# Will this change to a Trainium2 kernel pass its check?

The kernel runs 3 model parts in a row (fastc, vitl, phimoe) on the 8 cores of one Trainium2 chip. It is written with Tile and Bass and kept as a source tree under src/, which a build step joins into one file. The check builds it, runs it in the instruction-level simulator with the race detector on, and compares the outputs with a reference. The source before the change passes.

## The change

~~~diff
--- a/src/schedule.py
+++ b/src/schedule.py
@@ -67,7 +67,7 @@
     stream.start(15, behind=(v.mix_got,))
     own = Own(m, v)
     with opened(m, [h.last_got[:, :, :]], 1, "last") as cc:
-        project(m, v, h)
+        project(m, v, h, own)
         last_to_all(m, h, cc)
     with opened(m, [h.shares[:, :, :]], 1) as cc:
         last_mlp(m, v, h, own)
--- a/src/vitl/last.py
+++ b/src/vitl/last.py
@@ -6,7 +6,6 @@
     nc, pe, act, dve, rows = m.nc, m.pe, m.act, m.dve, slice(LAST, LAST + ROWS)
     with section(m, "vl_last") as done:
         own.begin(done)
-        own.up(12)
         ps = [m.arena.bank(6)[:, ROWS * j : ROWS * j + ROWS] for j in range(4)]
         for j in range(4):
             for k in range(8):
--- a/src/vitl/mlp.py
+++ b/src/vitl/mlp.py
@@ -13,12 +13,13 @@
     def use(self, tick, *tensors):
         for t in tensors:
             self.used[tick[0], id(t)] = tick, t
-    def up(self, n):
+    def up(self, n, hT={}):
         m, v, nc = self.m, self.v, self.m.nc
         for t in range(self.t, self.t + n):
             b, w = self.banks.take(), v.up[t // 8]
             ps = m.arena.bank(b)[:, 0:128]
             for i, k in enumerate(in_turn(8)):
+                m.pe.wait(hT.get(k))
                 last = nc.tensor.matmul(ps, lhsT=w[:, k, t % 8 * 128 : t % 8 * 128 + 128], rhs=v.hT[:, k, :], start=i == 0, stop=i == 7)
             ready = m.pe.did(last)
             m.act.wait(ready)
--- a/src/vitl/project.py
+++ b/src/vitl/project.py
@@ -29,7 +29,7 @@
             last = nc.tensor.matmul(ps, lhsT=v.mixT[:, k, :], rhs=v.wo[:, k, cols], start=False, stop=n == 7)
         v.norm.part(m, 0, c, ps, pe.did(last))
     return x
-def project(m, v, h):
+def project(m, v, h, own):
     nc, pe, act, dve, s = m.nc, m.pe, m.act, m.dve, v.norm
     with section(m, "vl_project") as done:
         turner = Turner(m, done, v.mixT, 128)
@@ -42,15 +42,19 @@
         done.at(pe.now(), s.xn[0])
         done.at(act.now(), s.xn[0], v.shift, *s.own(), m.arena.pairs[2])
         ticks = turner.scaled(v.hT, 8, lambda k: v.cols("g_m", k), lambda k: v.cols("b_m", k))
-        keep_warm(m, 5)
+        done.at(ticks[3], v.cols.cols)
+        done.at(ticks[7], v.cols.cols)
+        keep_warm(m, 2)
         dve.wait(ticks[3], ticks[7])
         sent = dve.did(nc.vector.tensor_copy(out=h.last_send[:, :, :], in_=v.hT[:, :, LAST : LAST + ROWS]))
         done.at(sent, h.last_send)
         for ps, cols in x:
             dve.did(nc.vector.tensor_tensor(v.xb[:, cols], ps, v.b_down[:, cols], ALU.add))
-        done.pe = [m.const.ident, m.const.pick, m.arena.pairs[0]]
-        done.act = [v.mixT, v.cols.cols]
-        done.dve = [v.mixT, v.cols.cols, v.xb, v.b_down, v.shift, *s.own(), *s.xn, *m.arena.pairs[1:3]]
+        own.begin(done)
+        own.up(12, dict(enumerate(ticks)))
+        own.end()
+        done.pe = [m.const.ident, m.const.pick]
+        done.dve = [v.xb, v.b_down, v.shift, *s.own(), *s.xn, *m.arena.pairs[1:3]]
         done.pool = [s.rstd, s.mv, m.const.half]
 def last_to_all(m, h, cc):
     cc.from_core(m, 7, h.last_got[:, :, :], h.last_send[:, :, :])
~~~

## Review

Nothing has been printed yet beyond the change itself, which moves twelve up-projection tiles from last.py into project.py. This look is to find out what the full source of project.py does with banks, ticks and the done record.

~~~text
$ cat -n src/vitl/project.py | sed -n '1,65p'
1	from src.common.consts import add_row
2	from src.common.engines import section
3	from src.common.names import ALU
4	from src.common.norms import Turner, in_turn
5	from src.common.warm import keep_warm
6	from src.phimoe.config import LAST, ROWS
7	from src.vitl.config import EPS, SLOPE
8	def turn_bias(m, v):
9	    nc, dve, b = m.nc, m.dve, v.cols.at["b_up"]
10	    with section(m, "vl_bias") as done:
11	        both = v.cols.cols[:, b : b + 32].unsqueeze(1).to_broadcast([128, 2, 32])
12	        dve.wait(dve.did(nc.vector.tensor_scalar(v.up2[:, :, :], both, SLOPE, None, ALU.mult)))
13	        pid, twice = m.pid_dve, v.up2[:, :, :].rearrange("p a t -> p (a t)")
14	        for t, u, n in ((0, pid, 4), (4, (pid & 6) + ((pid + 1) & 1), 4), (8, (pid & 6) + 2, 24)):
15	            dve.did(nc.vector.tensor_copy(out=v.b_up[:, t : t + n], in_=twice[:, m.ds(u * 4, n)]))
16	        done.dve = [v.cols.cols, v.up2, v.b_up]
17	def add_mix(m, v, turner):
18	    nc, pe = m.nc, m.pe
19	    x = [(m.arena.bank(b)[:, 0:n], slice(c, c + n)) for b, c, n in ((4, 0, 512), (5, 512, 256), (2, 768, 256))]
20	    for ps, cols in x:
21	        add_row(m, ps, v.b_o[:, cols], 0, 128)
22	        y0 = slice(cols.start % 512, (cols.stop - 1) % 512 + 1)
23	        nc.tensor.matmul(ps, lhsT=m.const.ident[:, :], rhs=v.xr[:, y0], start=False, stop=False)
24	    turner.flip(lambda k: v.mix_got[:, k, :], 8)
25	    mixT = turner.plain(v.mixT[:, :, :], 8)
26	    for c, (ps, cols) in enumerate(x):
27	        for n, k in enumerate(in_turn(8)):
28	            pe.wait(mixT[k])
29	            last = nc.tensor.matmul(ps, lhsT=v.mixT[:, k, :], rhs=v.wo[:, k, cols], start=False, stop=n == 7)
30	        v.norm.part(m, 0, c, ps, pe.did(last))
31	    return x
32	def project(m, v, h):
33	    nc, pe, act, dve, s = m.nc, m.pe, m.act, m.dve, v.norm
34	    with section(m, "vl_project") as done:
35	        turner = Turner(m, done, v.mixT, 128)
36	        x = add_mix(m, v, turner)
37	        done.at(pe.now(), v.mix_got, v.b_o, v.xr, v.mixT, v.wo, *m.arena.pairs[1:3])
38	        ready = s.by_both(m, x, EPS, v.shift)
39	        keep_warm(m, 9)
40	        turner.home = v.hT
41	        turner.flip(lambda k: s.xn[0][:, 128 * k : 128 * k + 128], 8, ready)
42	        done.at(pe.now(), s.xn[0])
43	        done.at(act.now(), s.xn[0], v.shift, *s.own(), m.arena.pairs[2])
44	        ticks = turner.scaled(v.hT, 8, lambda k: v.cols("g_m", k), lambda k: v.cols("b_m", k))
45	        keep_warm(m, 5)
46	        dve.wait(ticks[3], ticks[7])
47	        sent = dve.did(nc.vector.tensor_copy(out=h.last_send[:, :, :], in_=v.hT[:, :, LAST : LAST + ROWS]))
48	        done.at(sent, h.last_send)
49	        for ps, cols in x:
50	            dve.did(nc.vector.tensor_tensor(v.xb[:, cols], ps, v.b_down[:, cols], ALU.add))
51	        done.pe = [m.const.ident, m.const.pick, m.arena.pairs[0]]
52	        done.act = [v.mixT, v.cols.cols]
53	        done.dve = [v.mixT, v.cols.cols, v.xb, v.b_down, v.shift, *s.own(), *s.xn, *m.arena.pairs[1:3]]
54	        done.pool = [s.rstd, s.mv, m.const.half]
55	def last_to_all(m, h, cc):
56	    cc.from_core(m, 7, h.last_got[:, :, :], h.last_send[:, :, :])
~~~

In the change, Own.up gains a per-chunk wait on hT. This look is to find out how Own begins, ends, takes banks and records its uses in mlp.py.

~~~text
$ cat -n src/vitl/mlp.py | sed -n '1,75p'
1	from src.common.engines import Banks, section
2	from src.common.names import ACT, ALU
3	from src.common.norms import in_turn
4	from src.vitl.config import PIECES, SLOPE
5	class Own:
6	    def __init__(self, m, v):
7	        self.m, self.v, self.t, self.piece, self.k = m, v, 0, 0, 0
8	    def begin(self, done):
9	        self.done, self.banks, self.made, self.used = done, Banks(self.m, (0, 1, 2, 3)), {}, {}
10	    def end(self):
11	        for tick, tensor in self.used.values():
12	            self.done.at(tick, tensor)
13	    def use(self, tick, *tensors):
14	        for t in tensors:
15	            self.used[tick[0], id(t)] = tick, t
16	    def up(self, n):
17	        m, v, nc = self.m, self.v, self.m.nc
18	        for t in range(self.t, self.t + n):
19	            b, w = self.banks.take(), v.up[t // 8]
20	            ps = m.arena.bank(b)[:, 0:128]
21	            for i, k in enumerate(in_turn(8)):
22	                last = nc.tensor.matmul(ps, lhsT=w[:, k, t % 8 * 128 : t % 8 * 128 + 128], rhs=v.hT[:, k, :], start=i == 0, stop=i == 7)
23	            ready = m.pe.did(last)
24	            m.act.wait(ready)
25	            self.made[t] = m.act.did(nc.scalar.activation(out=v.hid[t // 8][:, t % 8, :], in_=ps, func=ACT.Silu, scale=SLOPE, bias=v.b_up[:, t : t + 1]))
26	            self.banks.give(b, self.made[t])
27	            self.use(ready, w, v.hT, m.arena.pairs[b // 2])
28	            self.use(self.made[t], v.hid[t // 8], v.b_up, m.arena.pairs[b // 2])
29	        self.t += n
30	    def down(self, n):
31	        m, v, nc = self.m, self.v, self.m.nc
32	        for i in range(n):
33	            (first, width, b), k = PIECES[self.piece], self.k
34	            ps, pair = m.arena.bank(b)[:, 0:width], m.arena.pairs[b // 2]
35	            m.pe.wait(self.made.get(k), None if k else self.banks.free.get(b))
36	            last = nc.tensor.matmul(ps, lhsT=v.hid[k // 8][:, k % 8, :], rhs=v.down[k // 8][:, k % 8, first : first + width], start=k == 0, stop=k == 31)
37	            self.k = (k + 1) % 32
38	            if k % 8 == 7 or i == n - 1:
39	                ready = m.pe.did(last)
40	                self.use(ready, v.hid[k // 8], v.down[k // 8], pair)
41	            if k == 31:
42	                m.dve.wait(ready)
43	                y1 = v.y1[self.piece]
44	                made = m.dve.did(nc.vector.scalar_tensor_tensor(y1[:, :], ps, 1 / SLOPE, v.xb[:, first : first + width], ALU.mult, ALU.add))
45	                self.use(made, y1, v.xb, pair)
46	                self.piece += 1
47	def rest(m, v, own, n):
48	    with section(m, "vl_rest") as done:
49	        own.begin(done)
50	        own.down(n)
51	        own.end()
~~~

The two files show that Own.up takes banks 0 to 3 from Banks, reads v.up, v.hT and v.b_up, and writes v.hid; last.py used to open with it. Where are section, Banks, Turner, keep_warm, did and wait defined?

~~~text
$ grep -rnE 'def (section|did|wait|now|at|take|give|flip|scaled|plain|keep_warm|by_both|part|own|add_row|in_turn|start|opened|from_core|turn_bias)\b|class ' src
src/vitl/mlp.py:5:class Own:
src/vitl/project.py:8:def turn_bias(m, v):
src/vitl/state.py:8:class Vitl:
src/vitl/fold.py:3:class Fold:
src/common/warm.py:8:def keep_warm(m, n, bank=0):
src/common/arena.py:4:class Arena:
src/common/arena.py:10:    def at(self, name, shape, dtype):
src/common/engines.py:2:class Line:
src/common/engines.py:5:    def did(self, ins):
src/common/engines.py:9:    def wait(self, *ticks):
src/common/engines.py:17:    def now(self):
src/common/engines.py:19:class Done:
src/common/engines.py:22:    def at(self, tick, *tensors):
src/common/engines.py:26:def section(m, name):
src/common/engines.py:42:class Banks:
src/common/engines.py:45:    def take(self):
src/common/engines.py:50:    def give(self, b, tick):
src/common/stream.py:7:class Batch:
src/common/stream.py:17:class Stream:
src/common/stream.py:32:    def start(self, *slots, behind=()):
src/common/machine.py:7:class Machine:
src/common/consts.py:3:class Consts:
src/common/consts.py:25:def add_row(m, out, rows, j, n, first=True, last=False):
src/common/columns.py:2:class Columns:
src/common/attention.py:4:class Attention:
src/common/exchange.py:5:class Opened:
src/common/exchange.py:37:    def from_core(self, m, rank, out, src):
src/common/exchange.py:47:def opened(m, outs, sends, stream=None):
src/common/norms.py:2:class Norm:
src/common/norms.py:13:    def part(self, m, g, c, x, ready):
src/common/norms.py:27:    def by_both(self, m, x, eps, shift):
src/common/norms.py:47:    def own(self):
src/common/norms.py:49:def in_turn(tiles, alone=False):
src/common/norms.py:52:class Turner:
src/common/norms.py:56:    def flip(self, src, tiles, xn=None, first=6):
src/common/norms.py:72:    def plain(self, out, tiles, of=None):
src/common/norms.py:81:    def scaled(self, out, tiles, gain, bias, func=ACT.Identity, alone=False):
src/phimoe/state.py:7:class Phimoe:
src/phimoe/prepare.py:4:class Constants:
src/build.py:43:class Module:
(44 lines in all)
~~~

The lines so far do not show what section and done do on entry and exit. What do section, done.at, did, wait and Banks do in engines.py?

~~~text
$ cat -n src/common/engines.py | sed -n '1,80p'
1	from contextlib import contextmanager
2	class Line:
3	    def __init__(self, sem, engine):
4	        self.engine, self.sem, self.n, self.seen = engine, sem, 0, {}
5	    def did(self, ins):
6	        ins.then_inc(self.sem, 1)
7	        self.n += 1
8	        return self, self.n
9	    def wait(self, *ticks):
10	        for tick in ticks:
11	            if tick is None:
12	                continue
13	            line, n = tick
14	            if self.seen.get(line, 0) < n:
15	                self.engine.wait_ge(line.sem, n)
16	                self.seen[line] = n
17	    def now(self):
18	        return self, self.n
19	class Done:
20	    def __init__(self):
21	        self.pe, self.act, self.dve, self.pool, self.more = [], [], [], [], {}
22	    def at(self, tick, *tensors):
23	        line, n = tick
24	        self.more.setdefault((line.sem, n), []).extend(tensors)
25	@contextmanager
26	def section(m, name):
27	    lines = {"pe": m.pe, "act": m.act, "dve": m.dve, "pool": m.pool}
28	    for line in lines.values():
29	        line.n, line.seen = 0, {}
30	    done, table = Done(), {}
31	    with m.tc.tile_critical(name=name, done=table):
32	        yield done
33	        for key, line in lines.items():
34	            tensors = getattr(done, key)
35	            assert line.n > 0 or not tensors, (name, key)
36	            if line.n:
37	                table.setdefault((line.sem, line.n), []).extend(whole(t) for t in tensors)
38	        for key, tensors in done.more.items():
39	            table.setdefault(key, []).extend(whole(t) for t in tensors)
40	def whole(t):
41	    return t[(slice(None),) * len(t.shape)]
42	class Banks:
43	    def __init__(self, m, banks):
44	        self.m, self.banks, self.turn, self.free = m, banks, 0, {}
45	    def take(self):
46	        b = self.banks[self.turn % len(self.banks)]
47	        self.turn += 1
48	        self.m.pe.wait(self.free.get(b))
49	        return b
50	    def give(self, b, tick):
51	        self.free[b] = tick
~~~

Line 19 of project.py gives x banks 4, 5 and 2, while mlp.py line 9 gives Own banks 0 to 3 with an empty free record, so bank 2 is in question. How does Turner.scaled map ticks to ACT and DVE?

~~~text
$ cat -n src/common/norms.py | sed -n '81,110p'
81	    def scaled(self, out, tiles, gain, bias, func=ACT.Identity, alone=False):
82	        m, half, ticks, (first, flipped) = self.m, tiles // 2, [], self.flipped
83	        for i in range(2):
84	            by_act = i == 0 or alone or func != ACT.Identity
85	            line = m.act if by_act else m.dve
86	            line.wait(flipped[i])
87	            for j in range(half):
88	                k, src = i * half + j, self._bank(first + i, half)[:, j, 0 : self.rows]
89	                if by_act:
90	                    t = m.nc.scalar.activation(out=out[:, k, :], in_=src, func=func, scale=gain(k), bias=bias(k))
91	                else:
92	                    t = m.nc.vector.tensor_scalar(out[:, k, :], src, gain(k), bias(k), ALU.mult, ALU.add)
93	                ticks.append(line.did(t))
94	            self._read(first + i, ticks[-1])
95	        return ticks
~~~

Bank 2 is named by both x and Own, but the lines so far do not show what a bank is. How does arena.py place banks, pairs and SBUF tensors?

~~~text
$ cat -n src/common/arena.py | sed -n '1,60p'
1	from src.common.memory import FIXED_AT, PLAN, RING_AT, SLAB, SLOT, verify
2	from src.common.names import BF16, F32
3	BANK = 512
4	class Arena:
5	    def __init__(self, nc):
6	        self.nc, self.sizes = nc, {}
7	        self.base = (nc.sbuf_base + 31) // 32 * 32
8	        self.slab = nc.alloc_sbuf_tensor("slab", [128, SLAB // 4], F32)
9	        self.pairs = [nc.alloc_psum_tensor(f"banks{2 * i}{2 * i + 1}", [128, 2, BANK], F32) for i in range(4)]
10	    def at(self, name, shape, dtype):
11	        size = 4 if dtype == F32 else 2
12	        for n in shape[1:]:
13	            size *= n
14	        self.sizes[name] = size
15	        return self.nc.alloc_sbuf_tensor_at(name, shape, dtype, offset=self.base + PLAN[name][0])
16	    def on(self, name, shape, dtype, offset):
17	        assert RING_AT <= offset < FIXED_AT + SLOT
18	        return self.nc.alloc_sbuf_tensor_at(name, shape, dtype, offset=self.base + offset)
19	    def check(self):
20	        assert self.sizes.keys() == PLAN.keys(), self.sizes.keys() ^ PLAN.keys()
21	        verify(self.sizes)
22	    def bank(self, i):
23	        return self.pairs[i // 2][:, i % 2, :]
24	    def bank16(self, i):
25	        return self.bank(i).bitcast(BF16)
~~~

arena.py imports PLAN from memory.py and places SBUF tensors through it, while the moved tiles now write v.hid in project. Which tensors stand on which offsets in the earlier phases?

~~~text
$ cat -n src/common/memory.py | sed -n '1,78p'
1	STAGES = ("start", "ffn1", "heads", "attend", "conv", "ffn2", "out",
2	          "enter", "vattend", "keys", "project", "mlp",
3	          "pattend", "leave")
4	SLAB = 212_000
5	RING_AT, SLOT, RING = 61_440, 16_384, 8
6	FIXED_AT = RING_AT + RING * SLOT
7	PLAN = {
8	    "ident": (0, "start", "leave"),
9	    "minus": (256, "start", "keys"),
10	    "pick": (512, "start", "project"),
11	    "half": (1856, "start", "pattend"),
12	    "fc_early_rows": (2048, "start", "ffn1"),
13	    "fc_up_rows_f1": (6144, "start", "ffn1"),
14	    "fc_up_rows_f2": (7168, "start", "ffn1"),
15	    "fc_taps_rows": (3072, "start", "heads"),
16	    "fc_rows": (2432, "start", "heads"),
17	    "fc_bias_rows": (4096, "start", "ffn2"),
18	    "fc_angles": (9216, "start", "ffn1"),
19	    "fc_mix_got": (16000, "start", "conv"),
20	    "fc_n_stats": (18048, "start", "out"),
21	    "fc_n_mv": (18112, "start", "out"),
22	    "fc_n_rstd": (18144, "start", "out"),
23	    "fc_n_xn0": (18176, "start", "out"),
24	    "fc_n_xn1": (19200, "start", "out"),
25	    "fc_mask": (32704, "start", "conv"),
26	    "fc_xin0": (32768, "start", "ffn1"),
27	    "fc_xin1": (33792, "start", "ffn1"),
28	    "fc_rinv": (60896, "start", "attend"),
29	    "tops": (210976, "start", "vattend"),
30	    "fc_early_cols": (2304, "ffn1", "ffn1"),
31	    "fc_b_ups_f1": (2880, "ffn1", "ffn1"),
32	    "fc_b_ups_f2": (2944, "ffn1", "ffn2"),
33	    "fc_cols": (2688, "ffn1", "ffn2"),
34	    "fc_taps_cols": (3328, "ffn1", "heads"),
35	    "fc_trig": (8192, "ffn1", "ffn1"),
36	    "fc_x": (9856, "ffn1", "out"),
37	    "fc_hT": (20224, "ffn1", "ffn2"),
38	    "fc_diag": (21568, "ffn1", "conv"),
39	    "fc_trigT": (30784, "ffn1", "heads"),
40	    "fc_rot": (31424, "ffn1", "heads"),
41	    "fc_hid": (34816, "ffn1", "ffn1", "ffn2", "ffn2"),
42	    "fc_wqk": (40960, "ffn1", "heads"),
43	    "fc_qT": (53760, "ffn1", "attend"),
44	    "fc_kT": (56352, "ffn1", "attend"),
45	    "fc_V": (58912, "ffn1", "attend"),
46	    "fc_raw": (13952, "heads", "heads"),
47	    "fc_straight": (35328, "heads", "heads"),
48	    "fc_turned": (36608, "heads", "heads"),
49	    "fc_qk": (49152, "heads", "attend"),
50	    "fc_v0": (51712, "heads", "attend"),
51	    "fc_v1": (52736, "heads", "attend"),
52	    "fc_mix_send": (13952, "attend", "conv"),
53	    "fc_PT0": (32768, "attend", "attend"),
54	    "fc_PT1": (36224, "attend", "attend"),
55	    "fc_rest": (60256, "attend", "attend"),
56	    "fc_part": (60768, "attend", "attend"),
57	    "fc_bc_g_out": (6144, "conv", "out"),
58	    "fc_bc_b_out": (7168, "conv", "out"),
59	    "fc_gate": (32768, "conv", "conv"),
60	    "fc_u": (35456, "conv", "conv"),
61	    "vl_c_all0": (51200, "conv", "enter"),
62	    "vl_c_all1": (56320, "conv", "enter"),
63	    "vl_rows": (208896, "conv", "ffn2"),
64	    "vl_bv": (209984, "conv", "out"),
65	    "vl_gb16": (209408, "conv", "out"),
66	    "ph_rows": (210496, "conv", "keys"),
67	    "ph_flag": (209440, "conv", "mlp"),
68	    "vl_V": (13952, "ffn2", "vattend"),
69	    "vl_b_o": (25600, "ffn2", "project"),
70	    "fc_y00": (40960, "ffn2", "vattend"),
71	    "vl_qT": (43008, "ffn2", "vattend"),
72	    "vl_kT": (47104, "ffn2", "vattend"),
73	    "vl_cols": (209152, "ffn2", "project"),
74	    "vl_gain": (209920, "ffn2", "ffn2"),
75	    "vl_bv2": (210240, "ffn2", "enter"),
76	    "fc_cT0": (16064, "out", "enter"),
77	    "fc_cT1": (16704, "out", "enter"),
78	    "fc_y01": (41984, "out", "vattend"),
~~~

Lines 1 to 78 of memory.py do not show v.hid. Where does it stand in PLAN, which tensors on its offsets are declared live in phase project, and what does verify compare?

~~~text
$ cat -n src/common/memory.py | sed -n '79,158p'
79	    "vl_bias": (209952, "out", "enter"),
80	    "vl_c": (2048, "enter", "enter"),
81	    "vl_rinv": (209536, "enter", "vattend"),
82	    "vl_up2": (12288, "enter", "enter"),
83	    "ph_gb_rows": (27648, "enter", "keys"),
84	    "vl_b_up": (12544, "enter", "pattend"),
85	    "vl_PT0": (2048, "vattend", "vattend"),
86	    "vl_PT1": (6144, "vattend", "vattend"),
87	    "vl_mix_send": (18432, "vattend", "project"),
88	    "vl_mix_got": (20480, "vattend", "mlp"),
89	    "vl_xr": (24576, "enter", "project"),
90	    "vl_b_down": (35840, "vattend", "project"),
91	    "ph_cols": (210752, "keys", "pattend"),
92	    "ph_gb": (210784, "keys", "pattend"),
93	    "ph_own_rows": (211904, "keys", "leave"),
94	    "ident32": (210944, "keys", "pattend"),
95	    "ph_mask": (211456, "keys", "pattend"),
96	    "ph_tiles16": (211520, "keys", "keys"),
97	    "ph_rot": (211648, "keys", "pattend"),
98	    "ph_avg": (14912, "keys", "pattend"),
99	    "ph_ones": (15168, "keys", "pattend"),
100	    "vl_mixT": (22528, "project", "project"),
101	    "vl_xb": (31744, "project", "leave"),
102	    "vl_n_stats": (37888, "project", "project"),
103	    "vl_n_mv": (27648, "project", "project"),
104	    "vl_n_rstd": (27680, "project", "project"),
105	    "vl_shift": (27712, "project", "project"),
106	    "vl_n_xn0": (38016, "project", "project"),
107	    "vl_hT": (40096, "project", "pattend"),
108	    "ph_last_send": (59392, "project", "mlp"),
109	    "vl_down3": (43008, "keys", "leave"),
110	    "ph_last_got": (28672, "project", "mlp"),
111	    "vl_hid0": (2048, "mlp", "leave"),
112	    "vl_hid1": (4096, "mlp", "leave"),
113	    "vl_hid2": (6144, "mlp", "leave"),
114	    "vl_hid3": (8192, "mlp", "leave"),
115	    "ph_last_x": (59904, "mlp", "mlp"),
116	    "ph_last_hid": (60928, "mlp", "mlp"),
117	    "ph_share": (12800, "mlp", "pattend"),
118	    "ph_shares": (22528, "mlp", "pattend"),
119	    "ph_y1T": (29184, "pattend", "leave"),
120	    "vl_y10": (10240, "pattend", "leave"),
121	    "ph_xT": (15680, "pattend", "pattend"),
122	    "ph_c": (15936, "pattend", "pattend"),
123	    "ph_sq": (16448, "pattend", "pattend"),
124	    "ph_diag": (16704, "pattend", "pattend"),
125	    "ph_root": (13312, "keys", "pattend"),
126	    "ph_cn": (16768, "pattend", "pattend"),
127	    "ph_scaled": (17280, "pattend", "pattend"),
128	    "ph_hT": (18304, "pattend", "pattend"),
129	    "ph_raw": (18944, "pattend", "pattend"),
130	    "ph_qk": (19104, "pattend", "pattend"),
131	    "ph_vT": (19264, "pattend", "pattend"),
132	    "ph_v_new": (19296, "pattend", "pattend"),
133	    "ph_sT": (19552, "pattend", "pattend"),
134	    "ph_s_new": (20064, "pattend", "pattend"),
135	    "ph_P": (20128, "pattend", "pattend"),
136	    "ph_Pn": (21216, "pattend", "pattend"),
137	    "ph_PT": (21760, "pattend", "pattend"),
138	    "ph_PT_new": (22016, "pattend", "pattend"),
139	    "ph_stats": (22144, "pattend", "pattend"),
140	    "ph_mix": (22176, "pattend", "leave"),
141	    "ph_mix_all": (26624, "pattend", "leave"),
142	    "vl_y11": (10752, "pattend", "leave"),
143	    "vl_y12": (11264, "leave", "leave"),
144	    "vl_y13": (11776, "leave", "leave"),
145	    "vl_y14": (12032, "leave", "leave"),
146	    "ph_mixT": (13376, "leave", "leave"),
147	    "ph_y2": (14400, "leave", "leave"),
148	    "ph_y2_all": (22528, "leave", "leave"),
149	}
150	def verify(sizes):
151	    index = STAGES.index
152	    spans = [(name, at, at + sizes[name], index(held[i]), index(held[i + 1])) for name, (at, *held) in PLAN.items() for i in range(0, len(held), 2)]
153	    for i, (name, lo, hi, first, last) in enumerate(spans):
154	        assert hi <= RING_AT or lo >= FIXED_AT + SLOT and hi <= SLAB, name
155	        for other, lo2, hi2, first2, last2 in spans[i + 1 :]:
156	            apart = hi <= lo2 or hi2 <= lo or last < first2 or last2 < first
157	            assert apart, f"{name} and {other} want the same bytes at the same time"
~~~

The call in engines.py line 31 shows tile_critical taking a done table, but not its meaning. Which pages of docs describe the done table?

~~~text
$ grep -rnE 'done=|tile_critical' docs
(library or docs, not printed)
~~~

PLAN sets vl_PT0 on bytes 2048 up and ends it in vattend, two stages before project, so hid0 and hid1 meet no project tensor. What does 02-tile.md say of done and the entry wait?

~~~text
$ cat -n docs/trainium-docs/programming-models/02-tile.md | sed -n '118,166p'
(library or docs, not printed)
~~~

Bank 2 is read by the DVE add of project.py line 50 and written by Own.up without a wait that is visible so far. What do the docs say of the race detector and of PSUM in it?

~~~text
$ grep -rnE '[Rr]ace detect|race_detect|detect_race|happens-before|vector clock' docs
(library or docs, not printed)
~~~

The grep pointed to 02-psum.md lines 189 and 206; by 02-tile.md line 118 the instructions of one critical section get no waits from Tile against each other, while by line 153, with a done table, Tile still orders them behind prior uses of the tensors they touch. What exact rule for banks does 02-psum.md give there?

~~~text
$ cat -n docs/trainium-docs/memories/02-psum.md | sed -n '180,212p'
(library or docs, not printed)
~~~

02-psum.md has the detector flag unordered accesses of two engines to one bank and quadrant. Does the check report such a pair on bank 2?

## Verdict

1. The change moves up tiles 0 to 11 from vl_last into vl_project, directly after the DVE adds of project.py line 50.
2. Bank 2: project.py line 19 places x columns 768 to 1023 in bank 2, and line 50 reads that bank last of the three. mlp.py line 9 creates Banks (0, 1, 2, 3) with an empty free record, so take for t=2 waits for nothing.
3. Before, the matmul stood in the next section, where Tile made it wait for the DVE value under which line 53 lists pairs[1]. Instructions of one body get no wait from Tile against each other.
4. Now, before the matmul of t=2, own.up makes PE wait only for hT ticks. The latest DVE tick is ticks[7], made before the copy of line 47 and the adds of line 50. No later DVE tick reaches PE, so the matmul of t=2 is unordered with the third add. The hazard fires.
5. hT reads: closed by the new waits, through norms.py lines 83 to 95.
6. hid0 and hid1: by memory.py lines 85, 111 and 112 they stand on bytes of vl_PT0, which ends in vattend. Closed by the section edge.
7. Releases: own.end lists pairs, w, hT, hid and b_up. cols is released at ticks 3 and 7. Closed.

Forecast: data race.

## The check

~~~text
tile_stack_fastc_vitl_phimoe.py: 39 modules, 2020 lines
E   concourse.bass_interp.WorkerRaceCondition: Worker process crashed during simulation: 1 (exit code 1), 2 (exit code 1), 3 (exit code 1), 4 (exit code 1), 5 (exit code 1), 6 (exit code 1), 7 (exit code 1), 8 (exit code 1)
E   Worker 1 raised bass_rust.PsumBankConflict: PSUM bank conflict (core 0): DVE READ(banks23) and the earlier PE WRITE(banks23) both use PSUM bank 2, partitions 0-31, and nothing orders them: the earlier instruction is PE instruction #1332 and engine DVE is only synchronized with PE instructions through #1306. Two engines may not access one 2048-byte PSUM bank within the same 32-partition quadrant at the same time, reads included and whether or not their bytes overlap (here partitions 0-127 on PE and 0-127 on DVE): the bank is one single-ported RAM per partition and the hardware does not arbitrate. On trn2 the NEFF runs to completion and NRT reports TRAINIUM_NC_ERROR_TYPE_PSUM_COLLISION (NRT_EXEC_COMPLETED_WITH_ERR, code 1004), a colliding read can return corrupted data and a colliding Activation or DVE write is mostly dropped; measured for every pairing of a PE write, an Activation read or write and a DVE read or write in one block, clean across quadrants and across banks. Order the two with a semaphore wait, or put them on different banks. (neuron-cc's scheduler fences such pairs,
E   Prior Instruction I-3834 :  PE Matmult out=[dt.float32@banks23_set:[[1024, 128], [1, 128]]] in=[dt.bfloat16@timed_kernel/vl_hT_197_set+384:[[1024, 128], [1, 128]], dt.bfloat16@timed_kernel/vl_up0_211_set+3328:[[8192, 128], [1, 128]]] start_tensor_calc=False stop_tensor_calc=True tile_size=(128, 128) tile_position=(0, 0)  update:S[did_pe]++1 layer=timed_kernel
E   Current Instruction I-3798 : DVE TensorTensor out=[dt.float32@timed_kernel/vl_xb_191_set+768:[[1024, 128], [1, 256]]] in=[dt.float32@banks23_set:[[1024, 128], [1, 256]], dt.bfloat16@timed_kernel/vl_b_down_190_set+768:[[1024, 128], [1, 256]]] op=AluOpType.add  update:S[did_dve]++1 layer=timed_kernel
E   Prior WRITE AP: PhysicalAccessPattern(ap=[[1024, 128], [1, 128]], offset=0, dtype=dt.float32, dynamic_ap_info=None, memref='banks23', memsetref='banks23_set', shape_register=None, bass_ap=None)
E   Current READ AP: PhysicalAccessPattern(ap=[[1024, 128], [1, 256]], offset=0, dtype=dt.float32, dynamic_ap_info=None, memref='banks23', memsetref='banks23_set', shape_register=None, bass_ap=None)
E   Prior Instruction Traceback:
E     File "test_sim_stack_fastc_vitl_phimoe.py", line 1161, in test_tile_stack_fastc_vitl_phimoe
E       _rtest()
E     File "test_sim_stack_fastc_vitl_phimoe.py", line 867, in test_tile_stack_fastc_vitl_phimoe
E       _ret = tile_stack_fastc_vitl_phimoe_kernel(tc, ins, outs)
E     File "src/main.py:12, in tile_stack_fastc_vitl_phimoe_kernel
E       schedule__run(common_machine__Machine(tc, ins, outs))
E     File "src/schedule.py:109, in schedule__run
E       schedule__phimoe(m, v, h, schedule__vitl(m, f, v, h, stream, y0_all))
E     File "src/schedule.py:70, in schedule__vitl
E       vitl_project__project(m, v, h, own)
E     File "src/vitl/project.py:54, in vitl_project__project
E       own.up(12, dict(enumerate(ticks)))
E     File "src/vitl/mlp.py:23, in up
E       last = nc.tensor.matmul(ps, lhsT=w[:, k, t % 8 * 128 : t % 8 * 128 + 128], rhs=v.hT[:, k, :], start=i == 0, stop=i == 7)
E   Current Instruction Traceback:
E     File "test_sim_stack_fastc_vitl_phimoe.py", line 1161, in test_tile_stack_fastc_vitl_phimoe
E       _rtest()
E     File "test_sim_stack_fastc_vitl_phimoe.py", line 867, in test_tile_stack_fastc_vitl_phimoe
E       _ret = tile_stack_fastc_vitl_phimoe_kernel(tc, ins, outs)
E     File "src/main.py:12, in tile_stack_fastc_vitl_phimoe_kernel
E       schedule__run(common_machine__Machine(tc, ins, outs))
E     File "src/schedule.py:109, in schedule__run
E       schedule__phimoe(m, v, h, schedule__vitl(m, f, v, h, stream, y0_all))
E     File "src/schedule.py:70, in schedule__vitl
E       vitl_project__project(m, v, h, own)
E     File "src/vitl/project.py:52, in vitl_project__project
E       dve.did(nc.vector.tensor_tensor(v.xb[:, cols], ps, v.b_down[:, cols], common_names__ALU.add))
E   (The other workers' errors are in this exception's `raised`, and on stderr.)
1 failed
~~~

## Finding the cause

The check reports such a pair: the DVE add of project.py line 52 reads bank 2 after the up matmul of mlp.py line 23 wrote it, with no order between them. The patch gives Own's bank record the tick of the last add. Does the check pass once PE waits for it?

The message is PsumBankConflict on PSUM bank 2: PE's matmul from mlp.py line 23, reached through own.up(12) at project.py line 54, wrote banks23 before the DVE tensor_tensor of project.py line 52 read 256 columns there. Line 19 keeps x columns 768 to 1023 in bank 2 until that third add. The added own.begin(done) builds Banks (0, 1, 2, 3) with an empty free record, so take lets t=2 through, and of DVE's ticks the hT waits reach only those before the adds. Both instructions stand in one body, where Tile puts no wait between them. Formerly the section edge, through pairs[1] in done.dve, ordered them. The added own.up(12) set it off. The patch records the tick of the third add as the release of bank 2, so take waits at t=2 while banks 0 and 1 still start early.

~~~diff
--- a/src/vitl/project.py
+++ b/src/vitl/project.py
@@ -51,6 +51,7 @@
         for ps, cols in x:
             dve.did(nc.vector.tensor_tensor(v.xb[:, cols], ps, v.b_down[:, cols], ALU.add))
         own.begin(done)
+        own.banks.give(2, dve.now())
         own.up(12, dict(enumerate(ticks)))
         own.end()
         done.pe = [m.const.ident, m.const.pick]
~~~

The conflict on bank 2 disappears, because PE waits for the third DVE add before the matmul of t=2. The kernel likely passes, since no other unordered access was found in the moved tiles.

~~~text
tile_stack_fastc_vitl_phimoe.py: 39 modules, 2021 lines
Relative error of output 0 in the simulator: 3.701e-03
Relative error of output 1 in the simulator: 4.550e-03
Relative error of output 2 in the simulator: 5.669e-03
1 passed
~~~

## Why

In the changed src/vitl/project.py the third DVE add into v.xb reads x columns 768 to 1023 from PSUM bank 2. The added own.begin(done) makes a Banks record with an empty free table, so Banks.take makes PE wait for nothing before the matmuls of t=2 into bank 2; the hT ticks that PE awaits precede the adds. The check raised PsumBankConflict between that DVE read and a PE matmul from own.up(12). Adding only own.banks.give(2, dve.now()) let the check pass, which bears this out.

Own's matmuls of t=2 into bank 2 held in the section after the one with the adds, with pairs[1] in done.dve, and in the same section behind the last add's tick, and failed in the same section without that tick.

Read before the verdict: src/vitl/project.py:1-65, src/vitl/mlp.py:1-75, src/common/engines.py:1-80, src/common/norms.py:81-110, src/common/arena.py:1-60, src/common/memory.py:1-78, src/common/memory.py:79-158, docs/trainium-docs/programming-models/02-tile.md:118-166, docs/trainium-docs/memories/02-psum.md:180-212.
